# Will this change to a Trainium2 kernel pass its check?

The kernel runs 4 model parts in a row (moonenc, mixerb, ret350, qwenmoe) on the 8 cores of one Trainium2 chip. It is written with Tile and Bass and kept as a source tree under src/, which a build step joins into one file. The check builds it, runs it in the instruction-level simulator with the race detector on, and compares the outputs with a reference. The source before the change passes.

## The change

~~~diff
--- a/src/common/norm.py
+++ b/src/common/norm.py
@@ -1,4 +1,17 @@
 from src.common.types import ALU
+def layer(k, s, x, parts, st, h, eps):
+    nc, n, mv = k.nc, len(parts), st["mv"]
+    rows = x.shape[0]
+    for i, part in enumerate(parts):
+        nc.vector.bn_stats(st["stats"][:, 6 * i : 6 * i + 6], part).then_inc(s.dve, 1)
+    nc.vector.wait_ge(s.dve, n)
+    nc.vector.bn_aggr(mv[:, 0:2], st["stats"][:, 0 : 6 * n]).then_inc(s.dve, 1)
+    nc.vector.wait_ge(s.dve, n + 1)
+    nc.vector.tensor_scalar(mv[:, 2:3], mv[:, 1:2], eps, None, op0=ALU.add).then_inc(s.dve, 1)
+    nc.gpsimd.wait_ge(s.dve, n + 2)
+    nc.gpsimd.tensor_tensor(mv[:, 3:4], mv[:, 2:3], k.c["minus_half"][0:rows, 0:1], op=ALU.pow).then_inc(s.pool, 1)
+    nc.vector.wait_ge(s.pool, 1)
+    nc.vector.tensor_scalar(h, x, mv[:, 0:1], mv[:, 3:4], op0=ALU.subtract, op1=ALU.mult).then_inc(s.dve, 1)
 def moments(nc, parts, stats, mv):
     for i, part in enumerate(parts):
         nc.vector.bn_stats(stats[:, 6 * i : 6 * i + 6], part)
--- /dev/null
+++ b/src/common/stream.py
@@ -0,0 +1,9 @@
+RING = 12
+def ring(tc):
+    return [tc.alloc_semaphore(f"ring{i}") for i in range(RING)]
+def issue(k, loads, first):
+    for i, (whole, part, src) in enumerate(loads, first):
+        sem = k.ring[i % RING]
+        with k.tc.tile_critical(name=f"load{i}", done={(sem, 16): [whole]}):
+            k.nc.sync.dma_start(out=part, in_=src).then_inc(sem, 16)
+
--- /dev/null
+++ b/src/common/ticks.py
@@ -0,0 +1,6 @@
+from collections import namedtuple
+Ticks = namedtuple("Ticks", "pe act dve pool")
+SETS = 3
+def alloc(tc):
+    return [Ticks(*(tc.alloc_semaphore(f"{e}{i}") for e in Ticks._fields)) for i in range(SETS)]
+
--- a/src/common/transposes.py
+++ b/src/common/transposes.py
@@ -1,6 +1,7 @@
 def blocks(nc, out, src, ident, width):
-    rows = src.shape[0]
-    first = src.start_partition()
+    rows, first = src.shape[0], src.start_partition()
     for i in range(src.shape[1] // width):
-        nc.tensor.transpose(out[:, i, :], src[:, i * width : (i + 1) * width], ident[first : first + rows, first : first + rows])
+        eye = ident[first : first + rows, first : first + rows]
+        last = nc.tensor.transpose(out[:, i, :], src[:, i * width : (i + 1) * width], eye)
+    return last
 
--- a/src/moonenc/attention.py
+++ b/src/moonenc/attention.py
@@ -1,14 +1,19 @@
 from src.common import exchange, norm, transposes
 from src.common.types import ACT, ALU, AX
 from src.moonenc.config import CHUNKS, EPS, HEAD, HEADS, KB, NB, OWN, PAIRS, ROT, SCALE, WIDTH
-def normed(k, t, which):
+def normed(k, s, t, gain):
     nc, a = k.nc, k.arena
-    norm.moments(nc, [t["x"]], t["stats"], t["mv"])
-    norm.rstd(nc, t["mv"][:, 1:2], EPS, t["rs"][:, 0:1], k.c["minus_half"][0:OWN, 0:1])
-    norm.normalize(nc, t["h"], t["x"], t["mv"][:, 0:1], t["rs"][:, 0:1])
     ps = a.bank16(0, 0)[0:KB, 0 : NB * OWN].rearrange("p (b t) -> p b t", t=OWN)
-    transposes.blocks(nc, ps, t["h"], k.c["ident"], KB)
-    nc.vector.tensor_tensor(t["hT"], ps, which.unsqueeze(2).to_broadcast([KB, NB, OWN]), op=ALU.mult)
+    done = {}
+    with k.tc.tile_critical(name="normed", done=done):
+        norm.layer(k, s, t["x"], [t["x"]], t, t["h"], EPS)
+        nc.tensor.wait_ge(s.dve, 4)
+        transposes.blocks(nc, ps, t["h"], k.c["ident"], KB).then_inc(s.pe, 1)
+        nc.vector.wait_ge(s.pe, 1)
+        nc.vector.tensor_tensor(t["hT"], ps, gain.unsqueeze(2).to_broadcast([KB, NB, OWN]), op=ALU.mult).then_inc(s.dve, 1)
+        done[s.dve, 5] = [t["x"], t["stats"], t["mv"], t["h"], t["hT"], t["gain"], a.pairs[0][:]]
+        done[s.pool, 1] = [t["mv"], k.c["minus_half"]]
+        done[s.pe, 1] = [t["h"], k.c["ident"], a.pairs[0][:]]
 def project(k, t, w):
     nc, a = k.nc, k.arena
     outs = {"w_k": a.bank(1, 0), "w_v": a.bank(1, 1), "w_q": a.bank(2, 0)}
--- a/src/moonenc/plan.py
+++ b/src/moonenc/plan.py
@@ -25,7 +25,6 @@
 WORK = [
     ("stats", [OWN, 16], F32),
     ("mv", [OWN, 8], F32),
-    ("rs", [OWN, 8], F32),
     ("h", [OWN, WIDTH], BF16),
     ("hT", [KB, NB, OWN], BF16),
     ("qk", [OWN, 2, HEADS, 64], BF16),
--- a/src/moonenc/run.py
+++ b/src/moonenc/run.py
@@ -10,14 +10,14 @@
     load.tables(k, t)
     k.nc.vector.tensor_copy(t["x"], t["x16"])
     for i, w in enumerate(layers):
-        attention.normed(k, t, t["gain"][:, 0, i, :])
+        attention.normed(k, k.ticks[0], t, t["gain"][:, 0, i, :])
         attention.project(k, t, w)
         attention.gather(k, t, w)
         attention.chunks(k, t, w)
         attention.row_max(k, t, w)
         attention.attend(k, t, w)
         attention.output(k, t, w)
-        attention.normed(k, t, t["gain"][:, 1, i, :])
+        attention.normed(k, k.ticks[1], t, t["gain"][:, 1, i, :])
         ffn.up(k, t, w, i)
         ffn.down(k, t, w, i)
     k.nc.vector.tensor_copy(t["x16"], t["x"])
--- a/src/schedule.py
+++ b/src/schedule.py
@@ -1,4 +1,4 @@
-from src.common import arena, consts
+from src.common import arena, consts, stream, ticks
 from src.mixerb import run as mixerb
 from src.moonenc import run as moonenc
 from src.qwenmoe import run as qwenmoe
@@ -9,6 +9,8 @@
         self.arena = arena.Arena(self.nc)
         self.c = self.arena.pack(arena.CONST, arena.WORK, consts.plan())
         self.pid = self.nc.partition_id()
+        self.ticks = ticks.alloc(tc)
+        self.ring = stream.ring(tc)
 def run(tc, ins, outs):
     k = Kernel(tc, ins, outs)
     consts.build(k.nc, k.c)
~~~

## Review

The change moves the layer norm of moonenc into a tile_critical with hand-counted semaphores and allocates new ones in Kernel. Open: how often does the moonenc loop call normed, given two tick sets with fixed wait values?

~~~text
$ cat -n src/moonenc/run.py | sed -n '1,25p'
1	from src.common import exchange
2	from src.moonenc import attention, ffn, load, plan
3	from src.moonenc.config import LAYERS, WIDTH
4	def run(k):
5	    t, layers = plan.place(k.arena)
6	    load.tokens(k, t)
7	    load.small(k, t)
8	    for i in range(LAYERS):
9	        load.weights(k, layers[i], i)
10	    load.tables(k, t)
11	    k.nc.vector.tensor_copy(t["x"], t["x16"])
12	    for i, w in enumerate(layers):
13	        attention.normed(k, t, t["gain"][:, 0, i, :])
14	        attention.project(k, t, w)
15	        attention.gather(k, t, w)
16	        attention.chunks(k, t, w)
17	        attention.row_max(k, t, w)
18	        attention.attend(k, t, w)
19	        attention.output(k, t, w)
20	        attention.normed(k, t, t["gain"][:, 1, i, :])
21	        ffn.up(k, t, w, i)
22	        ffn.down(k, t, w, i)
23	    k.nc.vector.tensor_copy(t["x16"], t["x"])
24	    exchange.store_rows(k, t["x16"], k.outs[0], "y0", WIDTH)
25	    return t["x16"]
~~~

The change edits normed in moonenc attention, which calls norm and transposes. Open: which banks and tiles do the lines before and after normed use, and who reads rs or hT?

~~~text
$ cat -n src/moonenc/attention.py | sed -n '1,80p'
1	from src.common import exchange, norm, transposes
2	from src.common.types import ACT, ALU, AX
3	from src.moonenc.config import CHUNKS, EPS, HEAD, HEADS, KB, NB, OWN, PAIRS, ROT, SCALE, WIDTH
4	def normed(k, t, which):
5	    nc, a = k.nc, k.arena
6	    norm.moments(nc, [t["x"]], t["stats"], t["mv"])
7	    norm.rstd(nc, t["mv"][:, 1:2], EPS, t["rs"][:, 0:1], k.c["minus_half"][0:OWN, 0:1])
8	    norm.normalize(nc, t["h"], t["x"], t["mv"][:, 0:1], t["rs"][:, 0:1])
9	    ps = a.bank16(0, 0)[0:KB, 0 : NB * OWN].rearrange("p (b t) -> p b t", t=OWN)
10	    transposes.blocks(nc, ps, t["h"], k.c["ident"], KB)
11	    nc.vector.tensor_tensor(t["hT"], ps, which.unsqueeze(2).to_broadcast([KB, NB, OWN]), op=ALU.mult)
12	def project(k, t, w):
13	    nc, a = k.nc, k.arena
14	    outs = {"w_k": a.bank(1, 0), "w_v": a.bank(1, 1), "w_q": a.bank(2, 0)}
15	    for n, ps in outs.items():
16	        for b in range(NB):
17	            nc.tensor.matmul(ps[0:OWN, 0:WIDTH], t["hT"][:, b, :], w[n][:, b, :], start=b == 0, stop=b == NB - 1)
18	    turn(k, t, outs["w_k"], 1)
19	    v = t["v"].rearrange("p (h e) -> p h e", e=HEAD + 1)
20	    nc.scalar.copy(v[:, :, 0:HEAD], outs["w_v"][0:OWN, 0:WIDTH].rearrange("p (h e) -> p h e", e=HEAD))
21	    kps = a.bank16(0, 1)[:, 0 : PAIRS * OWN].rearrange("p (b t) -> p b t", t=OWN)
22	    transposes.blocks(nc, kps, t["qk"][:, 1].rearrange("p h e -> p (h e)"), k.c["ident"], 128)
23	    nc.vector.tensor_copy(t["kT"], kps.rearrange("p b t -> p (b t)"))
24	    turn(k, t, outs["w_q"], 0)
25	    qps = a.bank16(2, 1)[:, 0 : PAIRS * OWN].rearrange("p (b t) -> p b t", t=OWN)
26	    transposes.blocks(nc, qps, t["qk"][:, 0].rearrange("p h e -> p (h e)"), k.c["ident"], 128)
27	    for half in range(2):
28	        rows = slice(64 * half, 64 * half + 64)
29	        nc.vector.tensor_copy(t["qT"][rows, :, half * OWN : half * OWN + OWN], qps[rows])
30	def turn(k, t, ps, which):
31	    nc = k.nc
32	    src = ps[0:OWN, 0:WIDTH].rearrange("p (h e) -> p h e", e=HEAD)
33	    dst = t["qk"][:, which]
34	    c = t["turn_c"].unsqueeze(1).to_broadcast([OWN, HEADS, ROT])
35	    nc.vector.tensor_tensor(t["t1"], src[:, :, 0:ROT], c, op=ALU.mult)
36	    pairs = src[:, :, 0:ROT].rearrange("p h (n two) -> p h n two", two=2)
37	    t2 = t["t2"].rearrange("p h (n two) -> p h n two", two=2)
38	    s = t["turn_s"].rearrange("p (n two) -> p n two", two=2)
39	    for j in range(2):
40	        sj = s[:, :, j].unsqueeze(1).to_broadcast([OWN, HEADS, ROT // 2])
41	        nc.vector.tensor_tensor(t2[:, :, :, j], pairs[:, :, :, 1 - j], sj, op=ALU.mult)
42	    nc.vector.tensor_tensor(dst[:, :, 0:ROT], t["t1"], t["t2"], op=ALU.add)
43	    nc.scalar.copy(dst[:, :, ROT:HEAD], src[:, :, ROT:HEAD])
44	def gather(k, t, w):
45	    exchange.everyone(k.tc, w["k_all"], t["kT"], "R p f -> S p R f")
46	    exchange.everyone(k.tc, w["v_all"], t["v"], "R (j i) e -> S (R i) j e", sizes={"i": 16})
47	def chunks(k, t, w):
48	    k_all = w["k_all"].rearrange("p r (c t) -> p c r t", c=PAIRS)
49	    for j in range(CHUNKS):
50	        dst = t["keys"][:, j].rearrange("p c (r i) -> p c r i", i=16)
51	        k.nc.scalar.copy(dst, k_all[:, :, :, 16 * j : 16 * j + 16])
52	def row_max(k, t, w):
53	    nc, a = k.nc, k.arena
54	    for tile in (4, 0, 1, 2, 3):
55	        ps = a.bank(tile % 2)
56	        for half in range(2):
57	            for c in range(PAIRS) if tile == 4 else (tile,):
58	                lhs = t["qT"][:, c, 128:160] if tile == 4 else t["qT"][:, c, 0:128]
59	                rows = slice(32 * c, 32 * c + 32) if tile == 4 else slice(0, 128)
60	                keys = w["k_all"][:, 4 * half : 4 * half + 4, c * OWN : c * OWN + OWN]
61	                out = ps[rows, half, 0:320].rearrange("p (r t) -> p r t", t=OWN)
62	                nc.tensor.matmul(out, lhs, keys, start=True, stop=True, tile_position=(0, 32 * c) if tile == 4 else None)
63	        nc.vector.tensor_reduce(t["nmax"][:, tile : tile + 1], ps[:, :, 0:320], axis=AX.XY, op=ALU.max, negate=True)
64	        nc.vector.tensor_scalar(t["diag"][:, tile, :], k.c["ident"], t["nmax"][:, tile : tile + 1], None, op0=ALU.mult)
65	def attend(k, t, w):
66	    nc, a = k.nc, k.arena
67	    pv = a.bank(0, 0)
68	    for j in range(CHUNKS):
69	        ps = a.bank(2 + j % 2)
70	        for half in range(2):
71	            for c in (2 * half, 2 * half + 1):
72	                out = ps[:, half, (c % 2) * 160 : (c % 2) * 160 + 160]
73	                nc.tensor.matmul(out, t["keys"][:, j, c, :], t["qT"][:, c, :], start=c % 2 == 0, stop=False, skip_group_check=True)
74	            for c in (2 * half, 2 * half + 1):
75	                out = ps[:, half, (c % 2) * 160 : (c % 2) * 160 + 128]
76	                nc.tensor.matmul(out, k.c["ones"], t["diag"][:, c, :], start=False, stop=False, skip_group_check=True)
77	            out = ps[:, half, 0:320].rearrange("p (c q) -> p c q", q=160)[:, :, 128:160]
78	            rest = t["diag"][:, 4, 64 * half : 64 * half + 64].rearrange("p (c q) -> p c q", q=32)
79	            nc.tensor.matmul(out, k.c["ones"], rest, start=False, stop=True, skip_group_check=True)
80	        pt = t["pT"][:, j, :].rearrange("p (b q) -> p b q", b=2)
~~~

The change drops the tile rs in src/moonenc/plan.py. Open: where do the moonenc tiles lie, and which shapes have stats, mv, h and hT?

~~~text
$ cat -n src/moonenc/plan.py | sed -n '1,57p'
1	from src.common import arena
2	from src.common.types import BF16, F32
3	from src.moonenc.config import CHUNKS, FB, FF, HEAD, HEADS, KB, NB, OWN, PAIRS, ROT, WIDTH
4	WEIGHTS = [
5	    ("w_q", [KB, NB, WIDTH], BF16),
6	    ("w_k", [KB, NB, WIDTH], BF16),
7	    ("w_v", [KB, NB, WIDTH], BF16),
8	    ("w_o", [KB, NB, WIDTH], BF16),
9	    ("w_up", [KB, NB, FF], BF16),
10	    ("w_down", [128, FB, WIDTH], BF16),
11	]
12	SMALL = [
13	    ("cos", [OWN, ROT // 2], BF16),
14	    ("sin", [OWN, ROT // 2], BF16),
15	    ("turn_c", [OWN, ROT], F32),
16	    ("turn_s", [OWN, ROT], F32),
17	    ("gain", [KB, 2, 2, NB], BF16),
18	    ("b_up", [FB, 2, 128], BF16),
19	    ("b_down", [1, 2, WIDTH], BF16),
20	]
21	HAND = [
22	    ("x16", [OWN, WIDTH], BF16),
23	    ("x", [OWN, WIDTH], F32),
24	]
25	WORK = [
26	    ("stats", [OWN, 16], F32),
27	    ("mv", [OWN, 8], F32),
28	    ("rs", [OWN, 8], F32),
29	    ("h", [OWN, WIDTH], BF16),
30	    ("hT", [KB, NB, OWN], BF16),
31	    ("qk", [OWN, 2, HEADS, 64], BF16),
32	    ("t1", [OWN, HEADS, ROT], F32),
33	    ("t2", [OWN, HEADS, ROT], F32),
34	    ("qT", [128, PAIRS, 2 * OWN], BF16),
35	    ("kT", [128, PAIRS * OWN], BF16),
36	    ("v", [OWN, HEADS * (HEAD + 1)], BF16),
37	    ("keys", [128, CHUNKS, PAIRS, 128], BF16),
38	    ("nmax", [128, 8], F32),
39	    ("diag", [128, 5, 128], BF16),
40	    ("pT", [128, CHUNKS, HEADS * OWN], BF16),
41	    ("rsum", [OWN, HEADS], F32),
42	    ("hid", [128, FB, OWN], BF16),
43	]
44	LAND = [
45	    ("k_all", [128, 8, PAIRS * OWN], BF16),
46	    ("v_all", [128, CHUNKS, HEADS * (HEAD + 1)], BF16),
47	]
48	def place(a):
49	    t = a.pack(arena.CONST + 5 * 1024, arena.HAND, SMALL)
50	    t |= a.pack(arena.HAND, arena.WORK, HAND)
51	    t |= a.pack(arena.WORK, arena.LAND, WORK)
52	    layers = []
53	    for i, slot in enumerate((arena.SLOT_A, arena.SLOT_B)):
54	        w = a.pack(slot, slot + 37440, [(f"{n}{i}", s, d) for n, s, d in WEIGHTS])
55	        land = a.pack(arena.LAND + i * 9 * 1024 + 512 * i, arena.SLOT_A, [(f"{n}{i}", s, d) for n, s, d in LAND])
56	        layers.append({n[:-1]: ap for n, ap in (w | land).items()})
57	    return t, layers
~~~

plan.py imports src/common/arena.py; the new done entries name a.pairs[0]. Open: what are pairs, bank16 and pack, and how are addresses given out?

~~~text
$ cat -n src/common/arena.py | sed -n '1,39p'
1	import math
2	from src.common.types import BF16, BYTES, F32
3	SLAB = 207 * 1024
4	CONST = 0
5	HAND = 16 * 1024
6	WORK = 22 * 1024
7	LAND = 57 * 1024
8	SLOT_A = 90240
9	SLOT_B = SLOT_A + 37440
10	SLOT_C = SLOT_B + 37440
11	class Arena:
12	    def __init__(self, nc):
13	        self.nc = nc
14	        self.base = -(-nc.sbuf_base // 64) * 64
15	        nc.alloc_sbuf_tensor("slab", [128, (SLAB + 64) // 2], BF16)
16	        self.pairs = [nc.alloc_psum_tensor(f"pair{i}", [128, 1024], F32) for i in range(4)]
17	    def put(self, name, shape, dtype, offset):
18	        assert offset % 32 == 0, (name, offset)
19	        assert offset + math.prod(shape[1:]) * BYTES[dtype] <= SLAB, (name, offset)
20	        flat = self.nc.alloc_sbuf_tensor_at(
21	            name, [shape[0], math.prod(shape[1:])], dtype, offset=self.base + offset
22	        )
23	        return flat[:] if len(shape) == 2 else split(flat[:], shape[1:])
24	    def pack(self, base, limit, rows):
25	        out, at = {}, base
26	        for name, shape, dtype in rows:
27	            out[name] = self.put(name, shape, dtype, at)
28	            at += -(-math.prod(shape[1:]) * BYTES[dtype] // 32) * 32
29	        assert at <= limit, (base, at, limit)
30	        return out
31	    def bank(self, pair, half=None):
32	        t = self.pairs[pair]
33	        return split(t[:], [2, 512]) if half is None else t[:, half * 512 : half * 512 + 512]
34	    def bank16(self, pair, half):
35	        return self.bank(pair, half).bitcast(BF16)
36	def split(ap, dims):
37	    names = "abcdef"[: len(dims)]
38	    sizes = dict(zip(names, dims))
39	    return ap.rearrange(f"p ({' '.join(names)}) -> p {' '.join(names)}", **sizes)
~~~

Dropping rs moves every later moonenc WORK tile down by 32 bytes, kT and v among them, which exchange.everyone sends. src/common/norm.py holds the helpers that the new layer function replaces in moonenc. Open: do the old steps use the same operators, operands and engines as the new layer?

~~~text
$ cat -n src/common/norm.py | sed -n '1,10p'
1	from src.common.types import ALU
2	def moments(nc, parts, stats, mv):
3	    for i, part in enumerate(parts):
4	        nc.vector.bn_stats(stats[:, 6 * i : 6 * i + 6], part)
5	    nc.vector.bn_aggr(mv[:, 0:2], stats[:, 0 : 6 * len(parts)])
6	def rstd(nc, var, eps, out, minus_half):
7	    nc.gpsimd.tensor_scalar(out, var, eps, None, op0=ALU.add)
8	    nc.gpsimd.tensor_tensor(out, out, minus_half, op=ALU.pow)
9	def normalize(nc, out, x, mean, rs):
10	    nc.vector.tensor_scalar(out, x, mean, rs, op0=ALU.subtract, op1=ALU.mult)
~~~

The loop runs over layers, and plan.py lines 53 to 57 append two entries, so each of the two tick sets used serves two sections. Open: where does docs/ state the rules for done and tile_critical?

~~~text
$ grep -rnE 'tile_critical|done=|done\[|critical section' docs
(library or docs, not printed)
~~~

The grep pointed to docs/trainium-docs/programming-models/02-tile.md lines 118 to 160 on critical sections; line 147 says values listed in done count from entry. Open: what are the exact conditions on listed tiles, waits, drains and memory placed at fixed addresses?

~~~text
$ cat -n docs/trainium-docs/programming-models/02-tile.md | sed -n '114,178p'
(library or docs, not printed)
~~~

02-tile.md lines 147 and 157 say listed values count from entry and body waits on a listed semaphore get its entry count added, which removes the layer reuse worry. The plan lists h once. Open: which engines use h, pair 0 and x in the last lines of attention.py, and is rs read there?

~~~text
$ cat -n src/moonenc/attention.py | sed -n '80,99p'
80	        pt = t["pT"][:, j, :].rearrange("p (b q) -> p b q", b=2)
81	        nc.scalar.activation(pt, ps[:, :, 0:320], ACT.Exp, scale=SCALE)
82	        for h in range(HEADS):
83	            cols = slice(h * (HEAD + 1), (h + 1) * (HEAD + 1))
84	            lhs = t["pT"][:, j, h * OWN : h * OWN + OWN]
85	            first, last = j == 0 and h == 0, j == CHUNKS - 1
86	            nc.tensor.matmul(pv[0:OWN, cols], lhs, w["v_all"][:, j, cols], start=first, stop=last, skip_group_check=True)
87	def output(k, t, w):
88	    nc, a = k.nc, k.arena
89	    pv = a.bank(0, 0)[0:OWN, 0 : HEADS * (HEAD + 1)].rearrange("p (h e) -> p h e", e=HEAD + 1)
90	    nc.vector.reciprocal(t["rsum"], pv[:, :, HEAD])
91	    mix = t["h"].rearrange("p (h e) -> p h e", e=HEAD)
92	    nc.vector.tensor_tensor(mix, pv[:, :, 0:HEAD], t["rsum"].unsqueeze(2).to_broadcast([OWN, HEADS, HEAD]), op=ALU.mult)
93	    ps = a.bank16(0, 1)[0:KB, 0 : NB * OWN].rearrange("p (b t) -> p b t", t=OWN)
94	    transposes.blocks(nc, ps, t["h"], k.c["ident"], KB)
95	    nc.vector.tensor_copy(t["hT"], ps)
96	    out = a.bank(1, 0)[0:OWN, 0:WIDTH]
97	    for b in range(NB):
98	        nc.tensor.matmul(out, t["hT"][:, b, :], w["w_o"][:, b, :], start=b == 0, stop=b == NB - 1)
99	    nc.vector.tensor_tensor(t["x"], out, t["x"], op=ALU.add)
~~~

By line 160 of 02-tile.md, a tensor of the body that was placed with alloc_sbuf_tensor_at and is missing from done brings the drains back with a warning; by line 154 such placements count as aliases if they share bytes and their names differ. Two placements under one name are no aliases. Open: which other plans use the names x, h, stats, mv, gain, hT, ident, minus_half or rs?

~~~text
$ grep -rnE '"(x|h|stats|mv|gain|hT|ident|minus_half|rs|slab)"[],]' src
src/qwenmoe/attention.py:10:    norm.rstd(nc, r, EPS, r, k.c["minus_half"][rows, 0:1])
src/qwenmoe/attention.py:13:    transposes.blocks(nc, ps, t["n"][rows, :], k.c["ident"], 128)
src/qwenmoe/attention.py:46:        nc.tensor.matmul(ps[:, n - 128 : n], k.c["ident"], t["mask"], start=False, stop=True, skip_group_check=True)
src/qwenmoe/attention.py:55:        transposes.blocks(nc, tp, p, k.c["ident"], 128)
src/qwenmoe/load.py:25:            nc.tensor.transpose(ps[:, c * 128 : c * 128 + 128], t["qtrig"][:, j, c].rearrange("p d n -> p (d n)"), k.c["ident"])
src/mixerb/tokens.py:9:    norm.rstd(nc, t["mmv"][:, 1:2], EPS, t["mrs"][:, 0:1], k.c["minus_half"][0:OWN, 0:1])
src/mixerb/tokens.py:18:        lhs = k.c["ident"][0:TB, m : m + 1].to_broadcast([TB, CH])
src/mixerb/channels.py:7:    norm.rstd(nc, t["mmv"][:, 1:2], EPS, t["mrs"][:, 0:1], k.c["minus_half"][0:OWN, 0:1])
src/mixerb/channels.py:10:    transposes.blocks(nc, ps, t["hm2"], k.c["ident"], 128)
src/ret350/ffn.py:9:        nc.tensor.matmul(x2[:, half, :], k.c["ident"][0:OWN, 0:OWN], t["xr"][:, cols], start=True, stop=False)
src/ret350/retention.py:17:    norm.rstd(nc, t["rss"][:, 1:2], EPS_RMS, t["rss"][:, 1:2], k.c["minus_half"][0:OWN, 0:1])
src/ret350/retention.py:21:    transposes.blocks(nc, ps, t["hr"], k.c["ident"], 128)
src/ret350/retention.py:73:        norm.rstd(nc, mv[:, 1:2], EPS_LN, mv[:, 2:3], k.c["minus_half"][:, 0:1])
src/ret350/retention.py:77:        transposes.blocks(nc, ps, t["m"], k.c["ident"], 128)
src/ret350/load.py:24:            nc.tensor.transpose(ps[:, c * 128 : c * 128 + 128], t["trig"][:, j, c, :], k.c["ident"])
src/ret350/load.py:49:    by_row = k.c["ident"].rearrange("p (h f i) -> p f i h", h=4, f=2)
src/common/arena.py:15:        nc.alloc_sbuf_tensor("slab", [128, (SLAB + 64) // 2], BF16)
src/common/consts.py:4:        ("ident", [128, 128], BF16),
src/common/consts.py:6:        ("minus_half", [128, 8], F32),
src/common/consts.py:11:    nc.gpsimd.memset(c["minus_half"], -0.5)
src/common/consts.py:13:        c["ident"], c["ones"], pattern=[[-1, 128]], compare_op=ALU.is_equal, fill=0.0, base=0, channel_multiplier=1
src/moonenc/plan.py:17:    ("gain", [KB, 2, 2, NB], BF16),
src/moonenc/plan.py:23:    ("x", [OWN, WIDTH], F32),
src/moonenc/plan.py:26:    ("stats", [OWN, 16], F32),
src/moonenc/plan.py:27:    ("mv", [OWN, 8], F32),
src/moonenc/plan.py:28:    ("rs", [OWN, 8], F32),
src/moonenc/plan.py:29:    ("h", [OWN, WIDTH], BF16),
src/moonenc/plan.py:30:    ("hT", [KB, NB, OWN], BF16),
src/moonenc/run.py:11:    k.nc.vector.tensor_copy(t["x"], t["x16"])
src/moonenc/run.py:13:        attention.normed(k, t, t["gain"][:, 0, i, :])
src/moonenc/run.py:20:        attention.normed(k, t, t["gain"][:, 1, i, :])
src/moonenc/run.py:23:    k.nc.vector.tensor_copy(t["x16"], t["x"])
src/moonenc/attention.py:6:    norm.moments(nc, [t["x"]], t["stats"], t["mv"])
src/moonenc/attention.py:7:    norm.rstd(nc, t["mv"][:, 1:2], EPS, t["rs"][:, 0:1], k.c["minus_half"][0:OWN, 0:1])
src/moonenc/attention.py:8:    norm.normalize(nc, t["h"], t["x"], t["mv"][:, 0:1], t["rs"][:, 0:1])
src/moonenc/attention.py:10:    transposes.blocks(nc, ps, t["h"], k.c["ident"], KB)
src/moonenc/attention.py:11:    nc.vector.tensor_tensor(t["hT"], ps, which.unsqueeze(2).to_broadcast([KB, NB, OWN]), op=ALU.mult)
src/moonenc/attention.py:17:            nc.tensor.matmul(ps[0:OWN, 0:WIDTH], t["hT"][:, b, :], w[n][:, b, :], start=b == 0, stop=b == NB - 1)
src/moonenc/attention.py:22:    transposes.blocks(nc, kps, t["qk"][:, 1].rearrange("p h e -> p (h e)"), k.c["ident"], 128)
src/moonenc/attention.py:26:    transposes.blocks(nc, qps, t["qk"][:, 0].rearrange("p h e -> p (h e)"), k.c["ident"], 128)
(49 lines in all)
~~~

The names x, h, stats, mv, gain and hT stand in moonenc/plan.py. Output in attention.py lines 90 to 99 uses h, hT, pair 0 and x as ordinary code. Open: which banks and tiles does ffn.py use after the second normed, and does it read hT, x or rs?

~~~text
$ cat -n src/moonenc/ffn.py | sed -n '1,21p'
1	from src.common.types import ACT, ALU
2	from src.moonenc.config import FB, NB, OWN, WIDTH
3	GROUPS = [(0, 5), (5, 9), (9, 13)]
4	def up(k, t, w, i):
5	    nc, a = k.nc, k.arena
6	    for g, (lo, hi) in enumerate(GROUPS):
7	        ps = a.bank(1 + g // 2, g % 2)[:, 0 : (hi - lo) * OWN]
8	        nc.tensor.matmul(ps, t["b_up"][:, i, :], k.c["pick"][0:FB, lo:hi, :], start=True, stop=False, skip_group_check=True)
9	        for m in range(lo, hi):
10	            out = ps[:, (m - lo) * OWN : (m - lo) * OWN + OWN]
11	            for b in range(NB):
12	                lhs = w["w_up"][:, b, m * 128 : m * 128 + 128]
13	                nc.tensor.matmul(out, lhs, t["hT"][:, b, :], start=False, stop=b == NB - 1, skip_group_check=True)
14	        nc.scalar.activation(t["hid"][:, lo:hi, :], ps.rearrange("p (m t) -> p m t", t=OWN), ACT.Gelu_apprx_tanh)
15	def down(k, t, w, i):
16	    nc, a = k.nc, k.arena
17	    out = a.bank(3, 0)[0:OWN, 0:WIDTH]
18	    nc.tensor.matmul(out, k.c["ones"][0:1, 0:OWN], t["b_down"][:, i, :], start=True, stop=False)
19	    for m in range(FB):
20	        nc.tensor.matmul(out, t["hid"][:, m, :], w["w_down"][:, m, :], start=False, stop=m == FB - 1)
21	    nc.vector.tensor_tensor(t["x"], out, t["x"], op=ALU.add)
~~~

The last lines showed ffn.py reading hT and x but not rs. Semaphore supply and the 32-byte shift under the sends stay open. Open: does the changed kernel pass the check?

## Verdict

1. The change puts moonenc's norm, transposes and gain multiply into a tile_critical with done, moves the eps add from gpsimd to DVE, drops rs and allocates 24 semaphores. Tile ordered these steps before; hand waits do now.
2. Weightiest risk: plan.py lines 53 to 57 give two layers, so each used tick set serves two sections without a clear. 02-tile.md lines 147 and 157 close it: listed values count from entry, and Tile adds the entry count of a listed semaphore to the body's waits on it. The keys dve, pool and pe are all listed.
3. Counts: with one part, DVE increments for bn_stats, bn_aggr, add, normalize and multiply: 1+1+1+1+1 = 5. Pool waits 3, DVE waits pool 1, PE waits dve 4, DVE waits pe 1. Each read follows its write, and no wait forms a cycle.
4. Edges: x, stats, mv, h, hT, gain, ident, minus_half and pair 0 are listed at values reached at or after their last use. By line 153 Tile holds the body's instructions behind prior accesses to their tensors, and project, output and ffn behind the listed values where they depend on the body's use of listed tiles.
5. Placement: dropping rs moves later WORK tiles down 32 bytes; pack keeps multiples of 32 and the limit. Placements by alloc_sbuf_tensor_at on shared bytes under different names are aliases (line 154); the listed names did not repeat in the plan lines read.
6. Open, weighed as small: the free semaphore ids, alignment of the shifted sends, and the slab's overlap check. The unused ring likely costs ids alone. It comes out as passing.

Forecast: passes.

## The check

~~~text
tile_stack_moonenc_mixerb_ret350_qwenmoe.py: 34 modules, 1101 lines
Relative error of output 0 in the simulator: 4.083e-03
Relative error of output 1 in the simulator: 4.950e-03
Relative error of output 2 in the simulator: 7.371e-03
Relative error of output 3 in the simulator: 8.137e-03
1 passed
~~~

## What the pass rests on

The changed kernel passed, so the rebased counts held, though the pass does not show why. The safety rests on done listing s.pool, which lets layer two wait for its own pow. Open: what do docs/ say of when the detector reports SemaphoreRace and when RaceCondition?

~~~text
$ grep -rnE 'SemaphoreRace|RaceCondition' docs
(library or docs, not printed)
~~~

Open: where in lib/concourse are SemaphoreRace and RaceCondition described or raised?

~~~text
$ grep -rnE 'SemaphoreRace|RaceCondition' lib/concourse
(library or docs, not printed)
~~~

src/ now holds the changed kernel. Open: do lines 4 to 16 of the changed attention.py stand as in the diff, with the done entries for dve, pool and pe?

~~~text
$ cat -n src/moonenc/attention.py | sed -n '4,17p'
4	def normed(k, s, t, gain):
5	    nc, a = k.nc, k.arena
6	    ps = a.bank16(0, 0)[0:KB, 0 : NB * OWN].rearrange("p (b t) -> p b t", t=OWN)
7	    done = {}
8	    with k.tc.tile_critical(name="normed", done=done):
9	        norm.layer(k, s, t["x"], [t["x"]], t, t["h"], EPS)
10	        nc.tensor.wait_ge(s.dve, 4)
11	        transposes.blocks(nc, ps, t["h"], k.c["ident"], KB).then_inc(s.pe, 1)
12	        nc.vector.wait_ge(s.pe, 1)
13	        nc.vector.tensor_tensor(t["hT"], ps, gain.unsqueeze(2).to_broadcast([KB, NB, OWN]), op=ALU.mult).then_inc(s.dve, 1)
14	        done[s.dve, 5] = [t["x"], t["stats"], t["mv"], t["h"], t["hT"], t["gain"], a.pairs[0][:]]
15	        done[s.pool, 1] = [t["mv"], k.c["minus_half"]]
16	        done[s.pe, 1] = [t["h"], k.c["ident"], a.pairs[0][:]]
17	def project(k, t, w):
~~~

Lines 14 to 16 of attention.py stand as in the diff, and race_detector.pyi lines 41 and 42 make SemaphoreRace a kind of RaceCondition; the docs did not tell their patterns apart. Open: does the second use of a tick set fail once s.pool is no longer listed in done, with its tiles still listed under s.dve?

The key (s.pool, 1) in done makes Tile count the pool semaphore and add its count at entry to the body's wait_ge(s.pool, 1). Without the key the wait stays at 1 in the second layer, where the first layer has already brought the semaphore to 1. DVE then need not wait for the new pow, and normalize reads mv[:, 3:4] unordered with the gpsimd write. Listing minus_half under s.dve keeps every tile of the body listed, so the drains should stay away while the rebased count is lost.

~~~diff
--- a/src/moonenc/attention.py
+++ b/src/moonenc/attention.py
@@ -11,8 +11,7 @@
         transposes.blocks(nc, ps, t["h"], k.c["ident"], KB).then_inc(s.pe, 1)
         nc.vector.wait_ge(s.pe, 1)
         nc.vector.tensor_tensor(t["hT"], ps, gain.unsqueeze(2).to_broadcast([KB, NB, OWN]), op=ALU.mult).then_inc(s.dve, 1)
-        done[s.dve, 5] = [t["x"], t["stats"], t["mv"], t["h"], t["hT"], t["gain"], a.pairs[0][:]]
-        done[s.pool, 1] = [t["mv"], k.c["minus_half"]]
+        done[s.dve, 5] = [t["x"], t["stats"], t["mv"], t["h"], t["hT"], t["gain"], a.pairs[0][:], k.c["minus_half"]]
         done[s.pe, 1] = [t["h"], k.c["ident"], a.pairs[0][:]]
 def project(k, t, w):
     nc, a = k.nc, k.arena
~~~

The build likely succeeds and the simulator then stops in the second layer's section with a RaceCondition, likely a data race on mv between the gpsimd pow and the DVE normalize in norm.layer.

~~~text
tile_stack_moonenc_mixerb_ret350_qwenmoe.py: 34 modules, 1100 lines
E   concourse.bass_interp.WorkerRaceCondition: Worker process crashed during simulation: 1 (exit code 1), 2 (exit code 1), 3 (exit code 1), 4 (exit code 1), 5 (exit code 1), 6 (exit code 1), 7 (exit code 1), 8 (exit code 1)
E   Worker 1 raised bass_rust.RaceCondition: Single-core race (core 0)
E   READ(timed_kernel/mv_173) without proper synchronization with prior op WRITE(timed_kernel/mv_173) which is Pool instruction #19, but this READ is only synchronized with Pool instructions through #18.
E   Prior Instruction I-539 :  PL TensorTensor wait:S[DVE_88]>=30 out=[dt.float32@timed_kernel/mv_173_set+3:[[8, 80], [1, 1]]] in=[dt.float32@timed_kernel/mv_173_set+2:[[8, 80], [1, 1]], dt.float32@timed_kernel/minus_half_96_set:[[8, 80], [1, 1]]] op=AluOpType.pow  update:S[pool0]++1 layer=timed_kernel
E   Current Instruction I-541 : DVE TensorScalarPtr wait:S[pool0]>=1 out=[dt.bfloat16@timed_kernel/h_174_set:[[416, 80], [1, 416]]] in=[dt.float32@timed_kernel/x_171_set:[[416, 80], [1, 416]], dt.float32@timed_kernel/mv_173_set:[[8, 80], [1, 1]], dt.float32@timed_kernel/mv_173_set+3:[[8, 80], [1, 1]]] op0=AluOpType.subtract reverse0=False op1=AluOpType.mult reverse1=False apply_transpose=False is_tensor_scalar_addr=False is_scalar_tensor_tensor=False is_tensor_tensor_scan=False negate_second_output=False  update:S[dve0]++1 layer=timed_kernel
E   Prior WRITE AP: PhysicalAccessPattern(ap=[[8, 80], [1, 1]], offset=3, dtype=dt.float32, dynamic_ap_info=None, memref='timed_kernel/mv_173', memsetref='timed_kernel/mv_173_set', shape_register=None, bass_ap=None)
E   Current READ AP: PhysicalAccessPattern(ap=[[8, 80], [1, 1]], offset=3, dtype=dt.float32, dynamic_ap_info=None, memref='timed_kernel/mv_173', memsetref='timed_kernel/mv_173_set', shape_register=None, bass_ap=None)
E   Shadow view of prior WRITE:59
E   Shadow view of current READ:59
E   Prior Instruction Traceback:
E     File "test_sim_stack_moonenc_mixerb_ret350_qwenmoe.py", line 1161, in test_tile_stack_moonenc_mixerb_ret350_qwenmoe
E       _rtest()
E     File "test_sim_stack_moonenc_mixerb_ret350_qwenmoe.py", line 867, in test_tile_stack_moonenc_mixerb_ret350_qwenmoe
E       _ret = tile_stack_moonenc_mixerb_ret350_qwenmoe_kernel(tc, ins, outs)
E     File "src/main.py:8, in tile_stack_moonenc_mixerb_ret350_qwenmoe_kernel
E       schedule__run(tc, ins, outs)
E     File "src/schedule.py:18, in schedule__run
E       y0 = moonenc_run__run(k)
E     File "src/moonenc/run.py:13, in moonenc_run__run
E       moonenc_attention__normed(k, k.ticks[0], t, t["gain"][:, 0, i, :])
E     File "src/moonenc/attention.py:9, in moonenc_attention__normed
E       common_norm__layer(k, s, t["x"], [t["x"]], t, t["h"], moonenc_config__EPS)
E     File "src/common/norm.py:12, in common_norm__layer
E       nc.gpsimd.tensor_tensor(mv[:, 3:4], mv[:, 2:3], k.c["minus_half"][0:rows, 0:1], op=common_types__ALU.pow).then_inc(s.pool, 1)
E   Current Instruction Traceback:
E     File "test_sim_stack_moonenc_mixerb_ret350_qwenmoe.py", line 1161, in test_tile_stack_moonenc_mixerb_ret350_qwenmoe
E       _rtest()
E     File "test_sim_stack_moonenc_mixerb_ret350_qwenmoe.py", line 867, in test_tile_stack_moonenc_mixerb_ret350_qwenmoe
E       _ret = tile_stack_moonenc_mixerb_ret350_qwenmoe_kernel(tc, ins, outs)
E     File "src/main.py:8, in tile_stack_moonenc_mixerb_ret350_qwenmoe_kernel
E       schedule__run(tc, ins, outs)
E     File "src/schedule.py:18, in schedule__run
E       y0 = moonenc_run__run(k)
E     File "src/moonenc/run.py:13, in moonenc_run__run
E       moonenc_attention__normed(k, k.ticks[0], t, t["gain"][:, 0, i, :])
E     File "src/moonenc/attention.py:9, in moonenc_attention__normed
E       common_norm__layer(k, s, t["x"], [t["x"]], t, t["h"], moonenc_config__EPS)
E     File "src/common/norm.py:14, in common_norm__layer
E       nc.vector.tensor_scalar(h, x, mv[:, 0:1], mv[:, 3:4], op0=common_types__ALU.subtract, op1=common_types__ALU.mult).then_inc(s.dve, 1)
E   caused by RuntimeError: in instruction I-541: OpDebugInfo(OpDebugInfoData { op_name: None, tensorizer_id: None, filename: Some("tile_stack_moonenc_mixerb_ret350_qwenmoe.py"), lineno: Some(150), bass_funcname: Some("common_norm__layer"), kernel_name: Some("test_tile_stack_moonenc_mixerb_ret350_qwenmoe:timed_kernel"), 
E   (The other workers' errors are in this exception's `raised`, and on stderr.)
1 failed
~~~

## Why

src/moonenc/run.py gives ticks[0] to the first normed call of each of two layers, and nothing printed clears s.pool. 02-tile.md says that Tile tallies a semaphore listed in done until the context closes and raises the body's constant wait_ge values on it by the tally at the section's start. So DVE's wait in norm.layer stands for the current pow. With the s.pool key removed and minus_half moved under s.dve, the run stopped with a RaceCondition: DVE's normalize, waiting for pool0 >= 1, read mv column 3 unordered with the Pool pow. That this was the second layer is inferred; no run isolates the s.dve or s.pe keys. In these versions, normalize held where Tile or a wait on a listed s.pool ordered it behind the current pow, and raced where the reused s.pool was unlisted.

Read before the verdict: src/moonenc/run.py:1-25, src/moonenc/attention.py:1-80, src/moonenc/plan.py:1-57, src/common/arena.py:1-39, src/common/norm.py:1-10, docs/trainium-docs/programming-models/02-tile.md:114-178, src/moonenc/attention.py:80-99, src/moonenc/ffn.py:1-21.
